# Will this change to a Trainium2 kernel pass its check?

The kernel runs 3 model parts in a row (pe, gru, lumina) on the 8 cores of one Trainium2 chip. It is written with Tile and Bass and kept as a source tree under src/, which a build step joins into one file. The check builds it, runs it in the instruction-level simulator with the race detector on, and compares the outputs with a reference. The source before the change passes.

## The change

~~~diff
--- a/src/pe/front.py
+++ b/src/pe/front.py
@@ -3,9 +3,9 @@
 from src.lumina import load as l_load
 from src.pe import attention, ln_a, load, proj, qkv
 from src.pe import config as c
-PE = """H12 T0 H2 c0 c1 T1 c2 c3 c4 c5 B K0 T2 Q0 T3 V0 T4 T5 K1 k0 T6 Q1 q0 T7 V1 k1 T8 q1 T9 K2 k2
+PE = """H12 T0 H3 T1 H2 B K0 T2 Q0 T3 V0 c0 c1 T4 c2 c3 c4 c5 T5 K1 k0 T6 Q1 q0 T7 V1 k1 T8 q1 T9 K2 k2
         P0 Q2 P1 V2 P2 V3 q2 P3 V4 P4 h1 P5 h1"""
-ACT = "D0 D1 T0 T1 W c0 c1 T2 c2 c3 B K0 T3 c4 c5 Q0 V0 T4 T5 K1 T6 Q1 T7 V1 T8 T9 K2 Q2 V2 V3 V4"
+ACT = "T0 W T1 B K0 T2 Q0 D0 T3 V0 c0 c1 D1 T4 c2 c3 c4 c5 T5 K1 T6 Q1 T7 V1 T8 T9 K2 Q2 V2 V3 V4"
 DVE = """S0 G0 S1 N0 G1 S2 N1 A W G2 S3 N2 G3 S4 N3 G4 S5 N4 G5 S6 N5 G6 S7 N6 G7 S8 N7 G8 S9 N8 G9 k0 q0 N9 k1 q1 k2
          M0 M1 M2 M3 q2 M4 M5"""
 UNIT = {"K": lambda g: 2 * g, "Q": lambda g: 2 * g + 1}
--- a/src/pe/load.py
+++ b/src/pe/load.py
@@ -4,14 +4,17 @@
 VECS = (("pe_g_m", 0, 8), ("pe_b_m", 8, 8), ("pe_b_up", 16, 32))
 BC = ("pe_ls_a", "pe_b_o", "pe_ls_m", "pe_b_down")
 def first(nc, t, ins, stream):
-    k = {}
-    act, sp = nc.scalar, nc.sync
+    k = {"w": [], "cs": []}
+    sp, pool = nc.sync, nc.gpsimd
     x = ins["pe_x"].rearrange("(n p) d -> p n d", p=128)
+    weights = {0: (1, "pe_w_k"), 1: (0, "pe_w_q"), 2: (2, "pe_w_v")}
     for i in range(c.TILES):
         k["x", i] = stream.load(sp, t["x"][:, i, :], x[:, i, :])
-    k["w"] = [stream.load(act, t["wraw"][:, m, :, :], ins[name].rearrange("(p j) n -> p j n", j=8)) for m, name in ((1, "pe_w_k"), (0, "pe_w_q"), (2, "pe_w_v"))]
-    k["cs"] = [x for j, name in enumerate(("pe_cos", "pe_sin")) for x in rope.load(stream, act, ins[name], t["csrow"], j, ((0, 4), (512, 4), (1024, 2)))]
-    pool = nc.gpsimd
+        if i in weights:
+            m, name = weights[i]
+            k["w"].append(stream.load(sp, t["wraw"][:, m, :, :], ins[name].rearrange("(p j) n -> p j n", j=8)))
+        if i in (3, 4):
+            k["cs"] += rope.load(stream, sp, ins[("pe_cos", "pe_sin")[i - 3]], t["csrow"], i - 3, ((0, 4), (512, 4), (1024, 2)))
     k["gb"] = [stream.load(pool, t["gb_a"][:, j, :], ins[name].rearrange("(p j) -> p j", j=8)) for j, name in enumerate(("pe_g_a", "pe_b_a"))]
     k["bqk"] = [stream.load(pool, t["bqk"][:, j : j + 1], ins[name].rearrange("(p o) -> p o", o=1)) for j, name in enumerate(("pe_b_q", "pe_b_k"))]
     k["bv"] = stream.load(pool, t["bvraw"][:, :], ins["pe_b_v"][:].partition_broadcast(1))
--- a/src/pe/qkv.py
+++ b/src/pe/qkv.py
@@ -22,18 +22,19 @@
 def table_block(nc, a, t, k, s, x):
     j, at, w, tile = block(x)
     s.cd.wait(nc.tensor, 2 * j + 2)
+    s.cs.wait(nc.tensor, x - 3)
+    s.vv.wait(nc.tensor, 1 if x == 2 else 0)
     for n in range(w):
-        last = rope.transpose(nc, t["csdup"], j, tile + n, w, n, k.ident, a.bank(2 + x, 128 * w))
+        last = rope.transpose(nc, t["csdup"], j, tile + n, w, n, k.ident, a.bank(4 + x % 4, 128 * w))
     s.ct.up(last)
 def store_block(nc, a, t, s, x):
     j, at, w, _ = block(x)
     s.ct.wait(nc.scalar, x + 1)
-    s.cs.up(nc.scalar.copy(t[("cosT", "sinT")[j]][:, at : at + 128 * w], a.bank(2 + x, 128 * w)))
+    s.cs.up(nc.scalar.copy(t[("cosT", "sinT")[j]][:, at : at + 128 * w], a.bank(4 + x % 4, 128 * w)))
 def project(nc, a, t, s, m):
     col, at, n, _ = unit(m)
     s.ws.wait(nc.tensor, 8)
     s.ht.wait(nc.tensor, (at + n) // 128)
-    s.cs.wait(nc.tensor, m % 2 + 1)
     s.qb.wait(nc.tensor, m - 1)
     ps = a.bank(2 + m % 2, n)
     for ch in range(c.K):
@@ -66,7 +67,7 @@
     s.ws.wait(nc.tensor, 8)
     s.ht.wait(nc.tensor, 2 * v + 2)
     s.be.wait(nc.tensor, 3)
-    s.cs.wait(nc.tensor, v % 2 + 5)
+    s.cs.wait(nc.tensor, 4 if v else 0)
     s.vv.wait(nc.tensor, v - 1)
     for i in range(2):
         ps = a.bank(6 + v % 2, 128, at=128 * i)
~~~

## Review

The change moves weight and cosine loads to the SP queue, reorders the PE and ACT programs, and moves the table transposes from banks 2 + x to banks 4 + x % 4 with new waits. What do the orders and the dispatch code in src/pe/front.py look like before the change?

~~~text
$ cat -n src/pe/front.py | sed -n '1,80p'
1	from src.common.sems import sems
2	from src.common.warm import warm
3	from src.lumina import load as l_load
4	from src.pe import attention, ln_a, load, proj, qkv
5	from src.pe import config as c
6	PE = """H12 T0 H2 c0 c1 T1 c2 c3 c4 c5 B K0 T2 Q0 T3 V0 T4 T5 K1 k0 T6 Q1 q0 T7 V1 k1 T8 q1 T9 K2 k2
7	        P0 Q2 P1 V2 P2 V3 q2 P3 V4 P4 h1 P5 h1"""
8	ACT = "D0 D1 T0 T1 W c0 c1 T2 c2 c3 B K0 T3 c4 c5 Q0 V0 T4 T5 K1 T6 Q1 T7 V1 T8 T9 K2 Q2 V2 V3 V4"
9	DVE = """S0 G0 S1 N0 G1 S2 N1 A W G2 S3 N2 G3 S4 N3 G4 S5 N4 G5 S6 N5 G6 S7 N6 G7 S8 N7 G8 S9 N8 G9 k0 q0 N9 k1 q1 k2
10	         M0 M1 M2 M3 q2 M4 M5"""
11	UNIT = {"K": lambda g: 2 * g, "Q": lambda g: 2 * g + 1}
12	def steps(order):
13	    for step in order.split():
14	        yield step[0], int(step[1:] or 0)
15	def section(tc, a, t, k, ins, stream):
16	    nc = tc.nc
17	    s = sems(tc, "pf", "vt vec bm be ws st ag ve rs hr tr ht cd ct cs pj qb rt t1 qc ro fr pv vv s mx nm nt st2 ex po ln rc nd pp wo fin")
18	    done = {}
19	    a.used.clear()
20	    with tc.tile_critical(name="pe_front", done=done):
21	        tk = load.first(nc, t, ins, stream)
22	        nc.scalar.preload_act_table_set("natural_log_exp_and_others")
23	        tk |= load.second(nc, t, ins, stream, tk)
24	        for i in range(c.TILES):
25	            ln_a.rstd(nc, t, k, s, i)
26	        qkv.frame(nc, t, s)
27	        for op, i in steps(PE):
28	            if op == "T":
29	                ln_a.transpose(nc, a, t, k, s, i)
30	            elif op == "B":
31	                ln_a.biases(nc, a, t, s, stream, tk)
32	            elif op in "Hh":
33	                s.vv.wait(nc.tensor, 5 if op == "h" else 0)
34	                warm(nc, a, t, i, 6 if op == "h" else 1)
35	            elif op == "c":
36	                qkv.table_block(nc, a, t, k, s, i)
37	            elif op == "P":
38	                attention.score_pair(nc, a, t, s, i)
39	            elif op == "V":
40	                qkv.values(nc, a, t, s, i)
41	            elif op in "KQ":
42	                qkv.project(nc, a, t, s, UNIT[op](i))
43	            else:
44	                qkv.rotate(nc, a, t, k, s, UNIT[op.upper()](i))
45	        for op, i in steps(ACT):
46	            if op == "D":
47	                qkv.duplicate(nc, t, s, stream, tk, i)
48	            elif op == "W":
49	                ln_a.scale_weights(nc, t, s, stream, tk, nc.scalar, range(3))
50	            elif op == "T":
51	                ln_a.evacuate(nc, a, t, s, i)
52	            elif op == "B":
53	                ln_a.store_biases(nc, a, t, s, stream, tk)
54	            elif op == "c":
55	                qkv.store_block(nc, a, t, s, i)
56	            elif op == "V":
57	                qkv.store_values(nc, a, t, s, i)
58	            else:
59	                qkv.add_bias(nc, a, t, s, UNIT[op](i))
60	        for op, i in steps(DVE):
61	            if op == "S":
62	                ln_a.stats(nc, t, s, stream, tk, i)
63	            elif op == "G":
64	                ln_a.aggregate(nc, t, s, i)
65	            elif op == "N":
66	                ln_a.normalize(nc, t, s, i)
67	            elif op == "M":
68	                attention.max_pair(nc, a, t, s, i)
69	            elif op == "A":
70	                ln_a.gain(nc, t, s, stream, tk)
71	            elif op == "W":
72	                ln_a.scale_weights(nc, t, s, stream, tk, nc.vector, range(3, 8))
73	            else:
74	                qkv.combine(nc, a, t, s, UNIT[op.upper()](i))
75	        attention.programs(nc, a, t, k, s)
76	        s.vv.wait(nc.sync, 5)
77	        s.ro.wait(nc.sync, 12)
78	        tk["w_down"] = load.down(nc, t, ins, stream, 1)
79	        tk |= l_load.modulation(nc, t, ins, stream)
80	        proj.fold_scale(nc, t, s, stream, tk)
~~~

The loop dispatches T, B, H, c, P, V, K, Q steps to ln_a, warm, qkv and attention, and ACT runs D, W, T, B, c, V, K, Q. Which banks and which semaphores do the functions in src/pe/qkv.py use?

~~~text
$ cat -n src/pe/qkv.py | sed -n '1,80p'
1	from concourse import mybir
2	from src.common import rope
3	from src.pe import config as c
4	AF = mybir.ActivationFunctionType
5	ALU = mybir.AluOpType
6	def unit(m):
7	    at, n = c.GROUPS[m // 2]
8	    return (0 if m % 2 else 1), at, n, ("QA", "QB") if m % 2 else ("KA", "KB")
9	def frame(nc, t, s):
10	    s.rs.wait(nc.gpsimd, c.TILES)
11	    jobs = [(name, slice(half, half + 64), 0.0) for name, half in (("QA", 64), ("QB", 0), ("KA", 64), ("KB", 0))]
12	    for name, rows, value in jobs + [("KA", slice(64, 65), 1.0), ("KB", slice(0, 1), 1.0)]:
13	        s.fr.wait(nc.gpsimd, s.fr.n)
14	        s.fr.up(nc.gpsimd.memset(t[name][rows, :], value))
15	def duplicate(nc, t, s, stream, tk, j):
16	    for ticket in tk["cs"][3 * j : 3 * j + 3]:
17	        stream.need(nc.scalar, ticket)
18	    for h in range(2):
19	        s.cd.up(rope.duplicate(nc, t["csrow"], t["csdup"], c.TILES, j, h))
20	def block(x):
21	    return x // 3, *((0, 4, 0), (512, 4, 4), (1024, 2, 8))[x % 3]
22	def table_block(nc, a, t, k, s, x):
23	    j, at, w, tile = block(x)
24	    s.cd.wait(nc.tensor, 2 * j + 2)
25	    for n in range(w):
26	        last = rope.transpose(nc, t["csdup"], j, tile + n, w, n, k.ident, a.bank(2 + x, 128 * w))
27	    s.ct.up(last)
28	def store_block(nc, a, t, s, x):
29	    j, at, w, _ = block(x)
30	    s.ct.wait(nc.scalar, x + 1)
31	    s.cs.up(nc.scalar.copy(t[("cosT", "sinT")[j]][:, at : at + 128 * w], a.bank(2 + x, 128 * w)))
32	def project(nc, a, t, s, m):
33	    col, at, n, _ = unit(m)
34	    s.ws.wait(nc.tensor, 8)
35	    s.ht.wait(nc.tensor, (at + n) // 128)
36	    s.cs.wait(nc.tensor, m % 2 + 1)
37	    s.qb.wait(nc.tensor, m - 1)
38	    ps = a.bank(2 + m % 2, n)
39	    for ch in range(c.K):
40	        last = nc.tensor.matmul(ps, lhsT=t["wqkv"][:, col, ch, :], rhs=t["hT"][:, ch, at : at + n], start=ch == 0, stop=ch == c.K - 1)
41	    s.pj.up(last)
42	def add_bias(nc, a, t, s, m):
43	    col, at, n, _ = unit(m)
44	    s.be.wait(nc.scalar, 2)
45	    s.pj.wait(nc.scalar, m + 1)
46	    s.qb.up(nc.scalar.activation(t["qk0"][:, col, at : at + n], a.bank(2 + m % 2, n), AF.Identity, bias=t["beff"][:, col : col + 1]))
47	def rotate(nc, a, t, k, s, m):
48	    col, at, n, _ = unit(m)
49	    s.qb.wait(nc.tensor, m + 1)
50	    s.cs.wait(nc.tensor, 6)
51	    s.t1.wait(nc.tensor, m - 1)
52	    s.rt.up(nc.tensor.matmul(a.bank(4 + m % 2, n), lhsT=k.rot, rhs=t["qk0"][:, col, at : at + n], start=True, stop=True))
53	def combine(nc, a, t, s, m):
54	    col, at, n, names = unit(m)
55	    cols = slice(at, at + n)
56	    q, tmp = t["qk0"][:, col, cols], t["rope_tmp"][:, m % 2, 0:n]
57	    s.cs.wait(nc.vector, 6)
58	    s.rt.wait(nc.vector, m + 1)
59	    s.t1.up(nc.vector.tensor_tensor(out=tmp, in0=a.bank(4 + m % 2, n), in1=t["sinT"][:, cols], op=ALU.mult))
60	    s.qc.up(nc.vector.tensor_tensor(out=q, in0=q, in1=t["cosT"][:, cols], op=ALU.mult))
61	    s.qc.wait(nc.vector, m + 1)
62	    for h, name in enumerate(names):
63	        rows = slice(64 * h, 64 * h + 64)
64	        s.ro.up(nc.vector.tensor_tensor(out=t[name][rows, cols], in0=q[rows], in1=tmp[rows], op=ALU.add))
65	def values(nc, a, t, s, v):
66	    s.ws.wait(nc.tensor, 8)
67	    s.ht.wait(nc.tensor, 2 * v + 2)
68	    s.be.wait(nc.tensor, 3)
69	    s.cs.wait(nc.tensor, v % 2 + 5)
70	    s.vv.wait(nc.tensor, v - 1)
71	    for i in range(2):
72	        ps = a.bank(6 + v % 2, 128, at=128 * i)
73	        for ch in range(c.K):
74	            nc.tensor.matmul(ps, lhsT=t["hT"][:, ch, 128 * (2 * v + i) : 128 * (2 * v + i) + 128], rhs=t["wqkv"][:, 2, ch, :], start=ch == 0, stop=False)
75	        last = nc.tensor.matmul(ps, lhsT=t["ones"][0:1, :], rhs=t["bvrow"][:, :], start=False, stop=True)
76	    s.pv.up(last)
77	def store_values(nc, a, t, s, v):
78	    s.pv.wait(nc.scalar, v + 1)
79	    out = t["V"][:, 2 * v : 2 * v + 2, :].rearrange("p n (x d) -> p n x d", x=3)[:, :, 0::2, :]
80	    s.vv.up(nc.scalar.copy(out, a.bank(6 + v % 2, 256).rearrange("p (n x d) -> p n x d", n=2, x=2)))
~~~

The dispatch lines of src/pe/front.py name ln_a.transpose, biases, evacuate, scale_weights and store_biases as neighbours of the moved steps. Which banks, semaphores and counts do these functions of src/pe/ln_a.py use?

~~~text
$ cat -n src/pe/ln_a.py | sed -n '1,80p'
1	from concourse import mybir
2	from src.common import norm
3	from src.pe import config as c
4	AF = mybir.ActivationFunctionType
5	ALU = mybir.AluOpType
6	def gain(nc, t, s, stream, tk):
7	    stream.need(nc.vector, tk["gb"][0])
8	    s.vec.up(nc.vector.tensor_copy(t["gain"][:, :], t["gb_a"][:, 0, :]))
9	def biases(nc, a, t, s, stream, tk):
10	    pe = nc.tensor
11	    for ticket in [tk["gb"][1]] + tk["w"] + [tk["bv"]]:
12	        stream.need(pe, ticket)
13	    s.ht.wait(pe, 2)
14	    b_a = t["gb_a"][:, 1, :]
15	    for m in range(2):
16	        for ch in range(c.K):
17	            pe.matmul(a.bank(1, 1, at=m), lhsT=t["wraw"][:, m, ch, :], rhs=b_a[:, ch : ch + 1], start=ch == 0, stop=ch == c.K - 1)
18	    row = a.bank(1, 128, rows=slice(0, 1), at=64)
19	    for ch in range(c.K):
20	        pe.matmul(row, lhsT=b_a[:, ch : ch + 1], rhs=t["wraw"][:, 2, ch, :], start=ch == 0, stop=False)
21	    s.bm.up(pe.matmul(row, lhsT=t["ones"][0:1, 0:1], rhs=t["bvraw"][:, :], start=False, stop=True))
22	def store_biases(nc, a, t, s, stream, tk):
23	    for ticket in tk["bqk"]:
24	        stream.need(nc.scalar, ticket)
25	    s.bm.wait(nc.scalar, 1)
26	    for m in range(2):
27	        s.be.up(nc.scalar.activation(t["beff"][:, m : m + 1], a.bank(1, 1, at=m), AF.Identity, bias=t["bqk"][:, m : m + 1]))
28	    s.be.up(nc.scalar.copy(t["bvrow"][:, :], a.bank(1, 128, rows=slice(0, 1), at=64)))
29	def scale_weights(nc, t, s, stream, tk, eng, chunks):
30	    s.vec.wait(eng, 1)
31	    for ticket in tk["w"]:
32	        stream.need(eng, ticket)
33	    for ch in chunks:
34	        out, w, g = t["wqkv"][:, :, ch, :], t["wraw"][:, :, ch, :], t["gain"][:, ch : ch + 1]
35	        if eng is nc.scalar:
36	            s.ws.up(eng.activation(out, w, AF.Copy, scale=g))
37	        else:
38	            s.ws.up(eng.tensor_scalar(out, w, g, None, ALU.mult))
39	def stats(nc, t, s, stream, tk, i):
40	    stream.need(nc.vector, tk["x", i])
41	    raw = t["raw"][:, i % 2, :]
42	    for j in range(2):
43	        s.st.up(nc.vector.bn_stats(out=raw[:, 6 * j : 6 * j + 6], in_=t["x"][:, i, 512 * j : 512 * j + 512]))
44	def aggregate(nc, t, s, i):
45	    s.st.wait(nc.vector, 2 * i + 2)
46	    s.ag.up(nc.vector.bn_aggr(out=t["mv"][:, i, :], in_=t["raw"][:, i % 2, :]))
47	def rstd(nc, t, k, s, i):
48	    s.ag.wait(nc.gpsimd, i + 1)
49	    s.rs.up(norm.rstd(nc, t["mv"][:, i, 1:2], t["rs"][:, i : i + 1], k.mhalf[:, 0:1], c.EPS, s.ve))
50	def normalize(nc, t, s, i):
51	    s.rs.wait(nc.vector, i + 1)
52	    s.tr.wait(nc.vector, i - 2)
53	    s.hr.up(norm.normalize(nc, t[f"hrow{i % 3}"][:, :], t["x"][:, i, :], t["mv"][:, i, 0:1], t["rs"][:, i : i + 1]))
54	def transpose(nc, a, t, k, s, i):
55	    s.hr.wait(nc.tensor, i + 1)
56	    s.ht.wait(nc.tensor, i - 1)
57	    s.be.wait(nc.tensor, 3 if i == 3 else 0)
58	    ps, h = a.bank_bf(i % 2), t[f"hrow{i % 3}"]
59	    for ch in range(c.K):
60	        last = nc.tensor.transpose(ps[:, 128 * ch : 128 * ch + 128], h[:, ch :: c.K], k.ident)
61	    s.tr.up(last)
62	def evacuate(nc, a, t, s, i):
63	    s.tr.wait(nc.scalar, i + 1)
64	    ps = a.bank_bf(i % 2).rearrange("p (c r) -> p c r", c=c.K)
65	    s.ht.up(nc.scalar.copy(t["hT"][:, :, 128 * i : 128 * i + 128], ps))
~~~

The lines show c0 to c5 moving to banks 4 to 7, which values and rotate also use, and new waits on cs and vv; risks are lost bank waits and stream queue blocking. The section in src/pe/front.py calls sems and warm and passes stream on, and src/pe/qkv.py calls rope; their definitions are still unread. In which files and lines of src/ are the functions sems, warm, load, need, duplicate, transpose, wait, up and bank defined?

~~~text
$ grep -rnE 'def (sems|warm|load|need|duplicate|transpose|wait|up|bank|bank_bf|score_pair|max_pair|programs)\b' src
src/pe/mlp.py:10:def up(nc, a, t, s, stream, tk, m):
src/pe/ln_m.py:47:def transpose(nc, a, t, k, s, own):
src/pe/ln_a.py:54:def transpose(nc, a, t, k, s, i):
src/pe/attention.py:16:def score_pair(nc, a, t, s, p):
src/pe/attention.py:27:def max_pair(nc, a, t, s, p):
src/pe/attention.py:103:def programs(nc, a, t, k, s):
src/pe/qkv.py:15:def duplicate(nc, t, s, stream, tk, j):
src/gru/drive.py:13:def transpose(nc, a, t, k, step):
src/common/warm.py:1:def warm(nc, a, t, n, bank=7, times=4):
src/common/arena.py:34:    def bank(self, i, cols=BANK, rows=slice(0, 128), at=0):
src/common/arena.py:39:    def bank_bf(self, i, cols=2 * BANK, rows=slice(0, 128), at=0):
src/common/stream.py:7:    def load(self, queue, out, in_):
src/common/stream.py:18:    def need(self, engine, ticket):
src/common/rope.py:3:def load(stream, queue, source, csrow, j, blocks):
src/common/rope.py:10:def duplicate(nc, csrow, out, n, j, h):
src/common/rope.py:13:def transpose(nc, dup, j, tile, w, n, ident, ps):
src/common/sems.py:6:    def up(self, inst, by=1):
src/common/sems.py:10:    def wait(self, engine, value):
src/common/sems.py:15:def sems(tc, prefix, names):
src/build.py:158:def load(name):
~~~

The grep pointed to src/common/arena.py lines 34 and 39. How does Arena place banks, and does it guard overlaps or only record them?

~~~text
$ cat -n src/common/arena.py | sed -n '1,70p'
1	from concourse import mybir
2	BF = mybir.dt.bfloat16
3	F32 = mybir.dt.float32
4	SIZE = {BF: 2, F32: 4}
5	REGIONS = {"A": (0, 65536), "B": (65536, 65536), "C": (131072, 16384), "D": (147456, 65344)}
6	TOTAL = 212800
7	BANK = 512
8	class Tensors(dict):
9	    def __init__(self, used):
10	        super().__init__()
11	        self.used = used
12	    def __getitem__(self, name):
13	        self.used.add(name)
14	        return super().__getitem__(name)
15	class Arena:
16	    def __init__(self, nc):
17	        self.nc = nc
18	        base = -(-nc.sbuf_base // 32) * 32
19	        self.slab = nc.alloc_sbuf_tensor("arena_slab", [128, TOTAL], mybir.dt.uint8)
20	        self.base = base
21	        self.pairs = [nc.alloc_psum_tensor(f"banks{2 * i}{2 * i + 1}", [128, 2 * BANK], F32) for i in range(4)]
22	        self.used = set()
23	        self.t = Tensors(self.used)
24	    def place(self, plan):
25	        for name, (region, offset, shape, dtype) in plan.items():
26	            start, room = REGIONS[region]
27	            size = SIZE[dtype]
28	            for n in shape[1:]:
29	                size *= n
30	            assert offset % 32 == 0 and offset + size <= room, (name, offset, size, room)
31	            assert name not in self.t, name
32	            self.t[name] = self.nc.alloc_sbuf_tensor_at(name, list(shape), dtype, offset=self.base + start + offset)
33	        return self.t
34	    def bank(self, i, cols=BANK, rows=slice(0, 128), at=0):
35	        start = BANK * (i % 2) + at
36	        assert start + cols <= 2 * BANK
37	        self.used.add(i // 2)
38	        return self.pairs[i // 2][rows, start : start + cols]
39	    def bank_bf(self, i, cols=2 * BANK, rows=slice(0, 128), at=0):
40	        return self.bank(i, cols // 2, rows, at // 2).bitcast(BF)
41	    def whole(self, *names):
42	        out = []
43	        for n in names:
44	            x = self.pairs[n] if isinstance(n, int) else dict.__getitem__(self.t, n)
45	            out.append(x[tuple(slice(None) for _ in x.shape)])
46	        return out
47	    def touched(self, *but):
48	        names = [n for n in self.used if n not in but]
49	        return self.whole(*sorted(names, key=str))
~~~

The grep pointed to src/common/stream.py lines 7 and 18 for load and need. Does a load wait on its queue for earlier loads, and which semaphore does a ticket name when tile, weight and table loads share the SP queue?

~~~text
$ cat -n src/common/stream.py | sed -n '1,40p'
1	DEPTH = 12
2	class Stream:
3	    def __init__(self, tc):
4	        self.tc = tc
5	        self.rings = {}
6	        self.seen = {}
7	    def load(self, queue, out, in_):
8	        key = str(queue.engine)
9	        if key not in self.rings:
10	            self.rings[key] = [0, [self.tc.alloc_semaphore(f"load_{key.split('.')[-1]}_{i}") for i in range(DEPTH)]]
11	        ring = self.rings[key]
12	        turn, sem = ring[0] // DEPTH, ring[1][ring[0] % DEPTH]
13	        if turn:
14	            queue.wait_ge(sem, 16 * turn)
15	        queue.dma_start(out=out, in_=in_).then_inc(sem, 16)
16	        ring[0] += 1
17	        return sem, 16 * (turn + 1)
18	    def need(self, engine, ticket):
19	        sem, value = ticket
20	        key = (str(engine.engine), sem.num)
21	        if value > self.seen.get(key, 0):
22	            engine.wait_ge(sem, value)
23	            self.seen[key] = value
~~~

Stream rings are kept per queue with twelve semaphores, so the SP ring now advances by nine further loads and the ACT ring by nine fewer. The grep pointed to src/common/sems.py lines 6 to 15. What does wait do with a value of zero or less, such as x - 3 for the first blocks, and how are counts kept?

~~~text
$ cat -n src/common/sems.py | sed -n '1,40p'
1	class Sem:
2	    def __init__(self, tc, name):
3	        self.sem = tc.alloc_semaphore(name)
4	        self.n = 0
5	        self.seen = {}
6	    def up(self, inst, by=1):
7	        inst.then_inc(self.sem, by)
8	        self.n += by
9	        return self.n
10	    def wait(self, engine, value):
11	        key = str(engine.engine)
12	        if value > self.seen.get(key, 0):
13	            engine.wait_ge(self.sem, value)
14	            self.seen[key] = value
15	def sems(tc, prefix, names):
16	    space = type("Sems", (), {})()
17	    for name in names.split():
18	        setattr(space, name, Sem(tc, f"{prefix}_{name}"))
19	    return space
~~~

Need and wait skip values already seen. The grep showed warm with default bank 7, and the new order has three H steps where c3 now also uses bank 7. Does warm write its bank with any semaphore or reader?

~~~text
$ cat -n src/common/warm.py | sed -n '1,30p'
1	def warm(nc, a, t, n, bank=7, times=4):
2	    ones = t["ones"][:, :].unsqueeze(1).broadcast_to([128, times, 128])
3	    for _ in range(n):
4	        last = nc.tensor.matmul(a.bank(bank, 128 * times).rearrange("p (n c) -> p n c", n=times), lhsT=t["ones"][:, :], rhs=ones, start=True, stop=True)
5	    return last
~~~

The call in front.py line 34 passes 1 as bank for H, so the new H2 after T1 overwrites bank 1, which evacuate reads, with no wait on ht. The group sizes decide whether K0 needs more transposes than the new order gives before it. What do TILES, K and GROUPS hold in src/pe/config.py?

~~~text
$ grep -rnE = src/pe/config.py
1:ROWS, D, HEADS, HEAD, HIDDEN = 1280, 1024, 16, 64, 4096
2:TILES = ROWS // 128
3:K = D // 128
4:EPS = 1e-5
5:SCALE = 0.125
6:FIRST = 512
7:G, E = 96, 64
8:STEPS, SEQ = 6, 16
9:GROUPS = ((0, 256), (256, 512), (768, 512))
~~~

GROUPS gives K0 256 columns, so ht 2 suffices. Whether the checker compares PSUM accesses of two engines is still unread. Which files and lines of lib/concourse hold the race detector and its messages?

~~~text
$ grep -rnE '[Rr]ace.?[Dd]etect|data race|semaphore race|SemaphoreRace|race_check|DataRace' lib/concourse
(library or docs, not printed)
~~~

The grep pointed to lib/concourse/race_detector.pyi, lines 42 and 112. What does the stub say counts as a data race and as a semaphore race?

~~~text
$ cat -n lib/concourse/race_detector.pyi | sed -n '1,75p'
(library or docs, not printed)
~~~

The stub lists race classes, one of which covers, among others, unordered uses of one PSUM bank by two engines in the same 32-partition quadrant; detector treatment of a reused ring semaphore stays unread. Bank 1 is decided by source lines: H2 behind T1 has no wait on ht. Does the check stop on that access?

## Verdict

1. The change reorders PE and ACT, moves the table blocks to banks 4 to 7, and puts weight and table loads on SP.
2. Bank 1, fires. front.py line 34 calls warm with bank 1 for H, and warm.py lines 2 to 4 write 512 columns. Before, H2 preceded T1. Now the order is T1 H2 B. ln_a.transpose 1 writes bank 1 (line 58); evacuate 1 reads it on ACT after tr 2 (lines 63 to 65). H2 waits only for vv 0, which sems.py line 12 skips; the wait for ht 2 stands in B (ln_a.py line 13), after H2. The PE write and the ACT read are unordered.
3. H3 before T1 is harmless: same engine, no reader between.
4. Banks 4 to 7, closed: c2 waits vv 1 for V0's bank 6; c4 and c5 wait cs 1 and 2; V1 follows rotate's cs 6 (qkv.py line 50). K0 and Q0 keep banks 2 and 3, now without tables.
5. Queues, closed: ACT D0 and D1 precede c0 and c3's evacuations; K0 needs ht 2 (GROUPS), given by T0 and T1.
6. SP ring: load 13, sin1, waits for x0's 16 (stream.py lines 13 to 14), so it cannot block for ever. The detector's rule on the reused semaphore is unread: open, likely harmless.
7. Step 2 weighs most: data race.

Forecast: data race.

## The check

~~~text
tile_stack_pe_gru_lumina.py: 40 modules, 1534 lines
E   concourse.bass_interp.WorkerRaceCondition: Worker process crashed during simulation: 1 (exit code 1), 2 (exit code 1), 3 (exit code 1), 4 (exit code 1), 5 (exit code 1), 6 (exit code 1), 7 (exit code 1), 8 (exit code 1)
E   Worker 1 raised bass_rust.PsumBankConflict: PSUM bank conflict (core 0): Activation READ(banks01) and the earlier PE WRITE(banks01) both use PSUM bank 1, partitions 0-31, and nothing orders them: the earlier instruction is PE instruction #33 and engine Activation is only synchronized with PE instructions through #31. Two engines may not access one 2048-byte PSUM bank within the same 32-partition quadrant at the same time, reads included and whether or not their bytes overlap (here partitions 0-127 on PE and 0-127 on Activation): the bank is one single-ported RAM per partition and the hardware does not arbitrate. On trn2 the NEFF runs to completion and NRT reports TRAINIUM_NC_ERROR_TYPE_PSUM_COLLISION (NRT_EXEC_COMPLETED_WITH_ERR, code 1004), a colliding read can return corrupted data and a colliding Activation or DVE write is mostly dropped; measured for every pairing of a PE write, an Activation read or write and a DVE read or write in one block, clean across quadrants and across banks. Order the two with a semaphore wait, or put them on different banks. (neuron-cc's scheduler f
E   Prior Instruction I-349 :  PE Matmult out=[dt.float32@banks01_set+512:[[1024, 128], [1, 512]]] in=[dt.bfloat16@timed_kernel/ones_155_set:[[128, 128], [0, 4], [1, 128]], dt.bfloat16@timed_kernel/ones_155_set:[[128, 128], [1, 128]]] start_tensor_calc=True stop_tensor_calc=True tile_size=(128, 128) tile_position=(0, 0)  layer=timed_kernel
E   Current Instruction I-674 : ACT TensorCopy wait:S[pf_tr]>=2 out=[dt.bfloat16@timed_kernel/hT_109_set+128:[[10240, 128], [1280, 8], [1, 128]]] in=[dt.bfloat16@banks01_set+1024:[[2048, 128], [1, 1024]]]  update:S[pf_ht]++1 layer=timed_kernel
E   Prior WRITE AP: PhysicalAccessPattern(ap=[[1024, 128], [1, 512]], offset=512, dtype=dt.float32, dynamic_ap_info=None, memref='banks01', memsetref='banks01_set', shape_register=None, bass_ap=None)
E   Current READ AP: PhysicalAccessPattern(ap=[[2048, 128], [1, 1024]], offset=1024, dtype=dt.bfloat16, dynamic_ap_info=None, memref='banks01', memsetref='banks01_set', shape_register=None, bass_ap=None)
E   Prior Instruction Traceback:
E     File "test_sim_stack_pe_gru_lumina.py", line 1161, in test_tile_stack_pe_gru_lumina
E       _rtest()
E     File "test_sim_stack_pe_gru_lumina.py", line 867, in test_tile_stack_pe_gru_lumina
E       _ret = tile_stack_pe_gru_lumina_kernel(tc, ins, outs)
E     File "src/main.py:8, in tile_stack_pe_gru_lumina_kernel
E       schedule__run(tc, ins, outs)
E     File "src/schedule.py:32, in schedule__run
E       tk = pe_front__section(tc, a, t, k, ins, stream)
E     File "src/pe/front.py:34, in pe_front__section
E       common_warm__warm(nc, a, t, i, 6 if op == "h" else 1)
E     File "src/common/warm.py:4, in common_warm__warm
E       last = nc.tensor.matmul(a.bank(bank, 128 * times).rearrange("p (n c) -> p n c", n=times), lhsT=t["ones"][:, :], rhs=ones, start=True, stop=True)
E   Current Instruction Traceback:
E     File "test_sim_stack_pe_gru_lumina.py", line 1161, in test_tile_stack_pe_gru_lumina
E       _rtest()
E     File "test_sim_stack_pe_gru_lumina.py", line 867, in test_tile_stack_pe_gru_lumina
E       _ret = tile_stack_pe_gru_lumina_kernel(tc, ins, outs)
E     File "src/main.py:8, in tile_stack_pe_gru_lumina_kernel
E       schedule__run(tc, ins, outs)
E     File "src/schedule.py:32, in schedule__run
E       tk = pe_front__section(tc, a, t, k, ins, stream)
E     File "src/pe/front.py:51, in pe_front__section
E       pe_ln_a__evacuate(nc, a, t, s, i)
E     File "src/pe/ln_a.py:65, in pe_ln_a__evacuate
E       s.ht.up(nc.scalar.copy(t["hT"][:, :, 128 * i : 128 * i + 128], ps))
E   (The other workers' errors are in this exception's `raised`, and on stderr.)
1 failed
~~~

## Finding the cause

The check reported a bank 1 conflict between the warm matmul of front.py line 34 and evacuate 1, as expected. Bank 7 could serve for warm if it has no other user ahead of c3. Does src/common, including consts with its early step, use any PSUM bank before pe_front?

~~~text
$ grep -rnE 'bank|psum|pairs|def (early|late)|nc\.tensor' src/common
src/common/norm.py:6:    return nc.tensor.matmul(ps, lhsT=mix, rhs=mv, start=True, stop=True)
src/common/warm.py:1:def warm(nc, a, t, n, bank=7, times=4):
src/common/warm.py:4:        last = nc.tensor.matmul(a.bank(bank, 128 * times).rearrange("p (n c) -> p n c", n=times), lhsT=t["ones"][:, :], rhs=ones, start=True, stop=True)
src/common/arena.py:21:        self.pairs = [nc.alloc_psum_tensor(f"banks{2 * i}{2 * i + 1}", [128, 2 * BANK], F32) for i in range(4)]
src/common/arena.py:34:    def bank(self, i, cols=BANK, rows=slice(0, 128), at=0):
src/common/arena.py:38:        return self.pairs[i // 2][rows, start : start + cols]
src/common/arena.py:39:    def bank_bf(self, i, cols=2 * BANK, rows=slice(0, 128), at=0):
src/common/arena.py:40:        return self.bank(i, cols // 2, rows, at // 2).bitcast(BF)
src/common/arena.py:44:            x = self.pairs[n] if isinstance(n, int) else dict.__getitem__(self.t, n)
src/common/consts.py:31:    def early(self, nc):
src/common/consts.py:35:    def late(self, nc):
src/common/rope.py:14:    return nc.tensor.matmul(ps[:, n :: w] if w > 1 else ps, lhsT=dup[:, j, tile, :], rhs=ident, start=True, stop=True, skip_group_check=True)
src/common/exchange.py:2:def scatter(tc, pairs, pattern="R p S f -> S p R f"):
src/common/exchange.py:3:    with tc.collective(replica_groups=ALL, shared_outs=[r for r, _ in pairs], sems=len(pairs)) as cc:
src/common/exchange.py:4:        for (recv, send), sem in zip(pairs, cc.sems):
~~~

The lines found in src/common show no PSUM write ahead of pe_front. In the section, bank 7 is first used by c3 on the same PE queue, behind each H step. Does moving the H warm matmuls from bank 1 to bank 7 let the check run through?

The message names PSUM bank 1: the PE matmul of warm (front.py line 34, warm.py line 4) wrote it, and the ACT copy of ln_a.evacuate 1 (ln_a.py line 65) reads it after waiting for pf_tr 2. The changed PE order has T1 H2 B, where the old one had H2 before T1. T1 puts its transposes into bank 1 and raises tr; ACT may then copy them. H2 follows on PE with bank 1 as its target and a wait for vv 0, which emits nothing; the first PE wait for ht 2 belongs to B, one step later. So the warm writes and the ACT read have no order, and the warm results also overwrite T1's transposes. The new PE line in front.py set it off.

~~~diff
--- a/src/pe/front.py
+++ b/src/pe/front.py
@@ -31,7 +31,7 @@
                 ln_a.biases(nc, a, t, s, stream, tk)
             elif op in "Hh":
                 s.vv.wait(nc.tensor, 5 if op == "h" else 0)
-                warm(nc, a, t, i, 6 if op == "h" else 1)
+                warm(nc, a, t, i, 6 if op == "h" else 7)
             elif op == "c":
                 qkv.table_block(nc, a, t, k, s, i)
             elif op == "P":
~~~

The check likely passes. The H matmuls write bank 7, which no other engine reads until c3 has rewritten it on PE behind them, so bank 1 keeps T1's transposes until evacuate 1 has read them. The remaining doubt is the detector's view of the longer SP ring.

~~~text
tile_stack_pe_gru_lumina.py: 40 modules, 1534 lines
Relative error of output 0 in the simulator: 3.135e-03
Relative error of output 1 in the simulator: 4.352e-03
Relative error of output 2 in the simulator: 4.836e-03
1 passed
~~~

## Why

In src/pe/front.py the changed PE order reads T1 H2 B. T1 writes PSUM bank 1 and raises tr, on which ACT's evacuate 1 waits before copying that bank into hT. The H2 warm matmuls also wrote bank 1, and the PE wait for ht 2 came in B, behind them. The check raised PsumBankConflict: ACT was synchronized with PE through #31, while the warm write was #33. H12, T0, H3 and T1 make 31 matmuls and transposes, so #33 fits the second of H2. With the H steps in bank 7 the check passed; that patch moved H12 and H3 too, and it is the message that points to H2.

Warm matmuls into bank 1 between T1 and the wait for ht 2 failed, whereas H2 ahead of T1 in bank 1, or behind T1 in bank 7, held.

Read before the verdict: src/pe/front.py:1-80, src/pe/qkv.py:1-80, src/pe/ln_a.py:1-80, src/common/arena.py:1-70, src/common/stream.py:1-40, src/common/sems.py:1-40, src/common/warm.py:1-30, lib/concourse/race_detector.pyi:1-75.
